# Will this change to a Trainium2 kernel pass its check?

The kernel runs 3 model parts in a row (ast, sdxl, stablelm) on the 8 cores of one Trainium2 chip. It is written with Tile and Bass and kept as a source tree under src/, which a build step joins into one file. The check builds it, runs it in the instruction-level simulator with the race detector on, and compares the outputs with a reference. The source before the change passes.

## The change

~~~diff
--- a/src/ast/attention.py
+++ b/src/ast/attention.py
@@ -33,7 +33,7 @@
         qkv.keys_queries(s, banks, source, weight, cfg.HEADS, lambda *which: cols.head_bias(i, *which), beside)
     with Section(env, f"a{i}_values") as s:
         banks = Banks(env)
-        beside = iter([lambda: None, lambda: [near() for near in Attention(s, banks, ()).near()]])
+        beside = iter([lambda: [near() for near in Attention(s, banks, ()).near()]])
         qkv.values(s, banks, source, weight, cfg.HEADS, cols.value_bias(i), beside)
     heads.exchange(env, cfg.HEADS)
     with Section(env, f"a{i}_attention") as s:
--- a/src/ast/config.py
+++ b/src/ast/config.py
@@ -6,7 +6,7 @@
 HEADS = WIDTH // HEAD // FOUR
 MINE = HEADS * HEAD
 HIDDEN = 3072 // FOUR // PART
-WARM, WARM_FAR, WARM_UP, WARM_OUT, WARM_NORM, WARM_SUM = (6, 0), (4, 1), 15, 6, 8, 4
+WARM, WARM_FAR, WARM_UP, WARM_OUT, WARM_NORM, WARM_SUM = (12, 0), (4, 1), 15, 6, 8, 4
 GATHER_WAVES = 3
 EPS = "eps5"
 ALL = ("core_a", "core_b", "hbm")
--- /dev/null
+++ b/src/common/fold.py
@@ -0,0 +1,29 @@
+from src.common.arena import Buffer
+from src.common.shapes import ALU, BF16, PART
+WIDTH = 960
+def buffers(first, last):
+    return [Buffer(f"folding{i}", [PART, WIDTH], BF16, first, last) for i in (0, 1)]
+class Fold:
+    def __init__(self, env, weight, folded, gain, bias):
+        self.env, self.weight, self.folded, self.gain, self.bias = env, weight, folded, gain, bias
+        self.unique, self.blocks = folded.shape[1], weight.shape[1]
+    def calls(self, s, cols):
+        vector, width = self.env.nc.vector, cols.stop - cols.start
+        def scaled(out, k, *needs):
+            return s.do("dve", vector.tensor_scalar, out=out, in0=self.weight[:, k, cols], scalar1=self.gain(k), scalar2=None, op0=ALU.mult, needs=needs)
+        def fold(k):
+            out, again = self.folded[:, k, cols], k + self.unique
+            if again >= self.blocks:
+                return scaled(out, k)
+            part = self.env.tile(f"folding{k % 2}")[:, :width]
+            needs = (scaled(part, again),)
+            return s.do("dve", vector.scalar_tensor_tensor, out=out, in0=self.weight[:, k, cols], scalar=self.gain(k), in1=part, op0=ALU.mult, op1=ALU.add, needs=needs)
+        return [lambda k=k: fold(k) for k in range(self.unique)]
+    def columns(self, s, out, at, count):
+        for b in range(count):
+            cols = slice(at + b * PART, at + (b + 1) * PART)
+            token = s.accumulate(out[:, b : b + 1], [(self.weight[:, k, cols], self.bias[:, k : k + 1]) for k in range(self.blocks)], mark=b == count - 1)
+        return token
+    def row(self, s, out, cols):
+        return s.accumulate(out, [(self.bias[:, k : k + 1], self.weight[:, k, cols]) for k in range(self.blocks)])
+
--- a/src/common/follow.py
+++ b/src/common/follow.py
@@ -25,30 +25,21 @@
             places, tokens = self.norm.turn(self.normed, ks, banks, applied[i])
             self.norm.spread(ks, places, tokens, banks, self.columns, self.gain, self.bias, self.pick)
 class FollowRounded(Follow):
-    def __init__(self, env, x, y, *rest, **more):
-        super().__init__(env, x, *rest, **more)
-        self.y, self.pieces = y, []
+    def __init__(self, env, x, y, normed, work, eps, columns, wave, total, pick=slice(None)):
+        super().__init__(env, x, normed, work, eps, columns, wave, None, None, pick)
+        self.y, self.repeated, self.pieces = y, total - x.shape[1], []
     def added(self, at, size, token):
         here = self.y[:, at : at + size]
         rounded = self.s.do("act", self.env.nc.scalar.copy, here, self.x[:, at : at + size], needs=(token,))
         self.norm.stats(here, rounded)
         self.pieces.append((at, size))
     def apply(self, at, end):
-        tokens = []
-        if at < self.width:
-            stop = min(end, self.width)
-            tokens.append(self.norm.apply(self.normed[:, at:stop], self.y[:, at:stop]))
-            self.first = self.first or tokens[0]
-        if end > self.width:
-            start, out = max(at, self.width), self.env.nc.vector.tensor_copy
-            tokens.append(self.s.do("dve", out, self.normed[:, start:end], self.normed[:, start - self.width : end - self.width], needs=(self.first,)))
-        return tokens
+        return [self.norm.apply(self.normed[:, at:end], self.y[:, at:end])]
     def end(self):
-        self.first, repeated = None, self.normed.shape[1] - self.width
         for i, (at, size) in enumerate(self.pieces):
-            if at + size <= repeated:
+            if at + size <= self.repeated:
                 self.norm.again(i)
-            elif at < repeated:
-                self.norm.stats(self.y[:, at:repeated])
+            elif at < self.repeated:
+                self.norm.stats(self.y[:, at : self.repeated])
         super().end()
 
--- a/src/common/mlp.py
+++ b/src/common/mlp.py
@@ -27,9 +27,10 @@
         rounds = [range(depth)] if first else source.rounds()
         begun = None if first else lambda: s.env.stream.signal(go)
         products.run(s, banks, source.tokens, jobs[first : first + BANKS], rounds, begun=begun)
-def down(s, banks, hidden, weight, depth, shares, turn):
+def down(s, banks, hidden, weight, depth, shares, turn, beside=()):
     env = s.env
     env.nc.scalar.preload_act_table_set(SOFTMAX_TABLE)
+    per = -(-len(beside) // sum(shares.waves))
     for c in range(sum(shares.waves)):
         bank = (turn + c) % BANKS
         def done(made, bank=bank, c=c):
@@ -38,6 +39,8 @@
             banks.release(bank, 1, s.do(engine, copy, shares.part(c), src, needs=(made,)))
         job = Job(weight, slice(c * PART, (c + 1) * PART), bank, done)
         products.run(s, banks, hidden.block, [job], [range(depth)], lambda k: hidden.ready[k])
+        for call in beside[c * per : (c + 1) * per]:
+            call()
 SOFTMAX_TABLE = "natural_log_exp_and_others"
 assert TOKENS == FOUR * SHARD
 
--- a/src/common/norm.py
+++ b/src/common/norm.py
@@ -38,7 +38,10 @@
         s, nc, done = self.s, self.env.nc, [None, None]
         for i, k in enumerate(ks):
             src, needs = places[k][:, pick], (tokens[i % 2],)
-            if i % 2:
+            if gain is None:
+                engine, copy = (("dve", nc.vector.tensor_copy), ("act", nc.scalar.copy))[i % 2]
+                done[i % 2] = s.do(engine, copy, out(k), src, needs=needs)
+            elif i % 2:
                 done[1] = s.do("act", nc.scalar.activation, out(k), src, ACT.Identity, bias=bias(k), scale=gain(k), needs=needs)
             else:
                 done[0] = s.do("dve", nc.vector.tensor_scalar, out=out(k), in0=src, scalar1=gain(k), scalar2=bias(k), op0=ALU.mult, op1=ALU.add, needs=needs)
--- a/src/main.py
+++ b/src/main.py
@@ -3,7 +3,7 @@
 from src.ast import config as ast_config
 from src.ast import layer as ast_layer
 from src.ast import plan as ast_plan
-from src.common import consts, heads, mlp, units
+from src.common import consts, fold, heads, mlp, units
 from src.common.arena import Arena, Buffer
 from src.common.env import Env
 from src.common.exchange import Exchange
@@ -27,6 +27,7 @@
         *consts.buffers(FIRST, LAST),
         *heads.buffers(FIRST, LAST),
         *units.buffers(FIRST, LAST),
+        *fold.buffers("s.fold", "s.up"),
         *(Buffer(f"work{i}", [PART, WORK], F32, FIRST, LAST) for i in (0, 1)),
         *ast_plan.buffers(),
         *sdxl_plan.buffers(),
@@ -41,7 +42,7 @@
         s_cols, l_cols = sdxl_weights.Vectors(env), stablelm_weights.Vectors(env)
         work = {
             **ast_layer.stages(env, lambda: sdxl_layer.first_norm(env, s_cols)),
-            **sdxl_layer.stages(env, s_cols, lambda: stablelm_layer.first_norm(env, l_cols)),
+            **sdxl_layer.stages(env, s_cols, lambda: stablelm_layer.first_norm(env, l_cols), lambda s: stablelm_layer.fold(env, s, l_cols)),
             **stablelm_layer.stages(env, l_cols),
         }
         schedule.run(env, work, {**ast_layer.loads(env), **sdxl_layer.loads(env), **stablelm_layer.loads(env)})
--- a/src/schedule.py
+++ b/src/schedule.py
@@ -1,7 +1,7 @@
 STAGES = (
     ["setup", "a0.norm", "a.vectors", "a0.qkv", "a0.attn", "s.vectors", "l.vectors", "a0.out", "a0.mnorm", "a0.up", "a0.down", "a0.sum"]
-    + ["a1.norm", "s.memory", "s.columns", "a1.qkv", "a1.attn", "s.source", "a1.out", "a1.mnorm", "a1.up", "a1.down", "a1.sum"]
-    + ["s.norm", "s.heads", "l.tables", "s.qkv", "s.attn", "s.out", "a.publish", "s.cross", "s.cout", "s.mnorm", "s.up", "a.store", "s.down", "s.sum"]
+    + ["a1.norm", "s.memory", "s.columns", "a1.qkv", "a1.attn", "s.source", "a1.out", "a1.mnorm", "a1.up", "a1.down", "s.fold", "a1.sum"]
+    + ["s.norm", "s.heads", "l.tables", "s.qkv", "s.attn", "s.out", "a.publish", "s.cross", "s.cout", "a.store", "s.mnorm", "s.up", "s.down", "s.sum"]
     + ["l.norm", "s.publish", "l.qkv", "l.attn", "l.out", "l.end"]
 )
 FIRST, LAST = STAGES[0], STAGES[-1]
--- a/src/sdxl/attention.py
+++ b/src/sdxl/attention.py
@@ -1,27 +1,51 @@
 from src.common import heads, qkv, rows
 from src.common.banks import Banks
+from src.common.fold import Fold
 from src.common.follow import FollowRounded
 from src.common.mixed import Mixed
 from src.common.quad import Quad
+from src.common.heads import SCALE
 from src.common.section import Section
 from src.common.units import Attention
 from src.sdxl import config as cfg, cross
+KEYS_QUERIES, VALUES = slice(0, 2 * cfg.MINE), slice(2 * cfg.MINE, 3 * cfg.MINE)
 def columns(env):
-    return Quad(env, "s.1", cfg.COLS, cfg.GATHER_WAVES, merged=True)
+    return Quad(env, "s.1", cfg.UNIQUE, cfg.FIRST_WAVES, merged=True)
 def follow(env, cols, before):
     quad, (x, y) = columns(env), before
-    return FollowRounded(env, x, y, env.tile("s.n1")[:], "work0", cfg.EPS, quad.mine, quad.size, lambda k: cols.col("g_a", k), lambda k: cols.col("b_a", k))
+    return FollowRounded(env, x, y, env.tile("s.n1")[:], "work0", cfg.EPS, quad.mine, quad.size, cfg.WIDTH)
 def gather(env):
     columns(env).send()
-def attend(env):
-    source, weight = columns(env), env.tile("s.wqkv")
+def folded(env, cols):
+    return Fold(env, env.tile("s.wqkv")[:], env.tile("s.wfold")[:], lambda k: cols.col("g_a", k), env.tile("s.bias16")[:])
+def fold(env, cols):
+    with Section(env, "s_fold") as s:
+        for call in folded(env, cols).calls(s, KEYS_QUERIES):
+            call()
+def biases(s, banks, fold):
+    vector, columns, row = s.env.nc.vector, s.env.tile("s.kqbias"), s.env.tile("s.vbias")
+    out = banks.flat(6)[:, : cfg.HEADS]
+    made = fold.columns(s, out, KEYS_QUERIES.start, cfg.HEADS)
+    s.do("dve", vector.tensor_copy, columns[:, 0, :], out, needs=(made,))
+    token = s.do("dve", vector.tensor_scalar_mul, columns[:, 1, :], out, SCALE)
+    out = banks.flat(7)[:1, : cfg.MINE]
+    s.do("dve", vector.tensor_copy, row[:], out, needs=(fold.row(s, out, VALUES),))
+    s.need("act", token)
+    s.need("dve", token)
+    return lambda block, part, scaled: columns[part, int(scaled), block : block + 1]
+def attend(env, cols):
+    source, weight = columns(env), env.tile("s.wfold")
     with Section(env, "s_project") as s:
-        banks = Banks(env)
-        s.warm(banks.flat(7), cfg.WARM)
-        qkv.keys_queries(s, banks, source, weight, cfg.HEADS, go="s.qkv")
+        banks, fold = Banks(env), folded(env, cols)
+        bias = biases(s, banks, fold)
+        for call in fold.calls(s, VALUES):
+            call()
+        s.warm(banks.flat(5), cfg.WARM)
+        qkv.keys_queries(s, banks, source, weight, cfg.HEADS, bias, go="s.qkv")
     with Section(env, "s_values") as s:
         banks = Banks(env)
-        qkv.values(s, banks, source, weight, cfg.HEADS, beside=iter([lambda: [near() for near in Attention(s, banks, ()).near()]]))
+        beside = iter([lambda: [near() for near in Attention(s, banks, ()).near()]])
+        qkv.values(s, banks, source, weight, cfg.HEADS, env.tile("s.vbias")[:], beside)
     heads.exchange(env, cfg.HEADS)
     with Section(env, "s_attention") as s:
         Attention(s, Banks(env), Mixed(env, "s", cfg.HEADS).outs()).run(cfg.WARM_FAR, "s.far", 1)
--- a/src/sdxl/config.py
+++ b/src/sdxl/config.py
@@ -3,13 +3,14 @@
 WIDTH = 1280
 NEXT_WIDTH = 2048
 COLS = WIDTH // PART
+UNIQUE = 768 // PART
 MEM = 128
 MEM_COLS = 2048 // PART
 HEADS = WIDTH // HEAD // FOUR
 MINE = HEADS * HEAD
 HIDDEN = 5120 // FOUR // PART
 WARM, WARM_FAR, WARM_UP, WARM_OUT, WARM_NORM, WARM_SUM = 3, (4, 1), 14, 6, 8, 4
-GATHER_WAVES = 5
+GATHER_WAVES, FIRST_WAVES = 5, 3
 EPS = "eps5"
 ALL = ("core_a", "core_b", "hbm")
 SHARDING = {
--- a/src/sdxl/layer.py
+++ b/src/sdxl/layer.py
@@ -12,22 +12,27 @@
     }
 def first_norm(env, cols):
     return attention.follow(env, cols, (env.tile("a.x")[:], env.tile("y0")[:]))
-def stages(env, cols, next_norm):
+def turn(env, cols):
+    cols.turn()
+    first = cols.at["b_a"]
+    env.nc.vector.tensor_copy(env.tile("s.bias16")[:], env.tile("s.cols")[:, first : first + cfg.COLS])
+def stages(env, cols, next_norm, next_fold):
     rows = lambda: (env.tile("y1")[:, : cfg.WIDTH], env.tile("y1.all")[:])
     return {
         "s.vectors": lambda: cols.load(),
-        "s.columns": lambda: cols.turn(),
+        "s.columns": lambda: turn(env, cols),
+        "s.fold": lambda: attention.fold(env, cols),
         "s.memory": lambda: memory.make(env),
         "s.source": lambda: memory.share(env),
         "s.heads": lambda: memory.spread(env),
         "s.norm": lambda: (attention.gather(env), enter(env, env.tile("y0"))),
-        "s.qkv": lambda: attention.attend(env),
+        "s.qkv": lambda: attention.attend(env, cols),
         "s.attn": lambda: attention.send(env),
         "s.out": lambda: attention.out(env, cols),
         "s.cross": lambda: cross.attend(env),
         "s.cout": lambda: cross.out(env, cols),
         "s.mnorm": lambda: mlp.gather(env),
-        "s.up": lambda: mlp.forward(env, cols),
+        "s.up": lambda: mlp.forward(env, cols, next_fold),
         "s.down": lambda: mlp.send(env),
         "s.sum": lambda: mlp.add(env, next_norm()),
         "s.publish": lambda: (publish.gather(env, *rows()), publish.store(env, env.outs[1], *rows())),
--- a/src/sdxl/mlp.py
+++ b/src/sdxl/mlp.py
@@ -13,7 +13,7 @@
     return Follow(env, env.tile("s.x")[:], env.tile("s.n2")[:], "work0", cfg.EPS, columns.mine, columns.size, lambda k: cols.col("g_m", k), lambda k: cols.col("b_m", k))
 def gather(env):
     Quad(env, "s.2", cfg.COLS, cfg.GATHER_WAVES).send()
-def forward(env, cols):
+def forward(env, cols, next_fold):
     source, shares = Quad(env, "s.2", cfg.COLS, cfg.GATHER_WAVES), Shares(env, "s", WAVES)
     per = cfg.HIDDEN // 2
     with Section(env, "s_mlp") as s:
@@ -25,7 +25,7 @@
             jobs.append(Job(env.tile(f"s.wgate{m // per}"), columns, bank, hidden.gelu(m, bank, cols.col("b_gate", m))))
             jobs.append(Job(env.tile(f"s.wup{m // per}"), columns, bank + 1, hidden.gate(m, bank + 1, cols.col("b_up", m))))
         mlp.up(s, banks, source, cfg.COLS, jobs, "s.up")
-        mlp.down(s, banks, hidden, env.tile("s.wdown"), cfg.HIDDEN, shares, 2 * cfg.HIDDEN)
+        mlp.down(s, banks, hidden, env.tile("s.wdown"), cfg.HIDDEN, shares, 2 * cfg.HIDDEN, next_fold(s))
 def send(env):
     Shares(env, "s", WAVES).send()
 def add(env, follow):
--- a/src/sdxl/plan.py
+++ b/src/sdxl/plan.py
@@ -38,11 +38,15 @@
         *cross(),
         Buffer("s.x", [SHARD, cfg.WIDTH], F32, "s.norm", "s.sum"),
         Buffer("s.wqkv", [PART, cfg.COLS, 3 * cfg.MINE], BF16, "a1.up", "s.qkv"),
+        Buffer("s.wfold", [PART, cfg.UNIQUE, 3 * cfg.MINE], BF16, "s.fold", "s.qkv"),
+        Buffer("s.bias16", [PART, cfg.COLS], BF16, "s.columns", "s.qkv"),
+        Buffer("s.kqbias", [PART, 2, cfg.HEADS], F32, "s.qkv", "s.qkv"),
+        Buffer("s.vbias", [1, cfg.MINE], BF16, "s.qkv", "s.qkv"),
         *(Buffer(f"s.wgate{h}", [PART, cfg.COLS, cfg.HIDDEN // 2 * PART], BF16, stage, "s.up") for h, stage in enumerate(("s.out", "s.cross"))),
         *(Buffer(f"s.wup{h}", [PART, cfg.COLS, cfg.HIDDEN // 2 * PART], BF16, stage, "s.up") for h, stage in enumerate(("s.out", "s.cross"))),
         Buffer("s.wdown", [PART, cfg.HIDDEN, cfg.WIDTH], BF16, "s.mnorm", "s.up"),
-        Buffer("s.n1", [SHARD, cfg.WIDTH], BF16, "a1.sum", "s.norm"),
-        *quad.buffers("s.1", cfg.COLS, cfg.GATHER_WAVES, "a1.sum", "s.qkv", "a1.mnorm", merged=True),
+        Buffer("s.n1", [SHARD, cfg.UNIQUE * PART], BF16, "a1.sum", "s.norm"),
+        *quad.buffers("s.1", cfg.UNIQUE, cfg.FIRST_WAVES, "a1.sum", "s.qkv", "a1.mnorm", merged=True),
         *mixed.buffers("s", cfg.HEADS, cfg.WIDTH, "s.qkv", "s.out", ("s.qkv",) * 3),
         Buffer("s.n2", [SHARD, cfg.WIDTH], BF16, "s.cout", "s.mnorm"),
         *quad.buffers("s.2", cfg.COLS, cfg.GATHER_WAVES, "s.cout", "s.up", "s.cross"),
--- a/src/stablelm/attention.py
+++ b/src/stablelm/attention.py
@@ -1,18 +1,32 @@
 from src.common.banks import Banks
+from src.common.fold import Fold
 from src.common.follow import FollowRounded
 from src.common.gathered import Gathered
+from src.common.heads import SCALE
 from src.common.section import Section
-from src.common.shapes import CORES, HEAD, PART, SHARD
+from src.common.shapes import ALU, CORES, HEAD, PART, SHARD
 from src.stablelm import config as cfg
 from src.stablelm.causal import Heads
 from src.stablelm.plan import EARLIEST, MEETINGS, ROWS
 from src.stablelm.project import BLOCKS, Projection
+def columns(env):
+    return Gathered(env, "l", cfg.UNIQUE, cfg.GATHER_WAVES)
 def follow(env, cols, before):
-    columns, (x, y) = Gathered(env, "l", cfg.COLS, cfg.GATHER_WAVES), before
-    gain, bias = (lambda k: cols.col("g_a", k)), (lambda k: cols.col("b_a", k))
-    return FollowRounded(env, x, y, env.tile("l.n")[:], "work1", cfg.EPS, columns.mine, columns.size, gain, bias, slice(1, SHARD, 2))
+    source, (x, y) = columns(env), before
+    return FollowRounded(env, x, y, env.tile("l.n")[:], "work1", cfg.EPS, source.mine, source.size, cfg.WIDTH, slice(1, SHARD, 2))
 def gather(env):
-    Gathered(env, "l", cfg.COLS, cfg.GATHER_WAVES).send(settle=True)
+    columns(env).send(settle=True)
+def folded(env, cols):
+    return Fold(env, env.tile("l.wqkv")[:], env.tile("l.wfold")[:], lambda k: cols.col("g_a", k), env.tile("l.bias16")[:])
+def fold(env, s, cols):
+    return folded(env, cols).calls(s, slice(0, 3 * cfg.MINE))
+def biases(s, banks, cols):
+    env, bias, count = s.env, s.env.tile("l.bias"), 3 * cfg.MINE // PART
+    out, at = banks.flat(7)[:, :count], cols.at["b_k"]
+    made = folded(env, cols).columns(s, out, 0, count)
+    summed = s.do("dve", env.nc.vector.tensor_tensor, out=bias[:], in0=out, in1=env.tile("l.cols")[:, at : at + count], op=ALU.add, needs=(made,))
+    token = s.do("dve", env.nc.vector.tensor_scalar_mul, env.tile("l.qbias")[:], bias[:, BLOCKS : 2 * BLOCKS], SCALE, needs=(summed,))
+    s.need("act", token)
 def share(env):
     y, width = env.tile("y1"), env.tile("s.x").shape[1]
     env.nc.vector.tensor_copy(y[:, width:], y[:, : cfg.WIDTH - width])
@@ -22,8 +36,9 @@
     outs = [mixed[i // 2][i % 2 * HEAD : (i % 2 + 1) * HEAD, :] for i in range(cfg.HEADS)]
     with Section(env, "l_attention") as s:
         banks = Banks(env)
+        biases(s, banks, cols)
         s.warm(banks.flat(0), cfg.WARM)
-        work = Projection(s, banks, cols, Gathered(env, "l", cfg.COLS, cfg.GATHER_WAVES))
+        work = Projection(s, banks, columns(env))
         heads = Heads(s, banks, work.ready, outs)
         work.run([lambda i=i: heads.scores(i) for i in (0, 1)])
         heads.run()
--- a/src/stablelm/config.py
+++ b/src/stablelm/config.py
@@ -1,13 +1,14 @@
 from src.common.shapes import CORES, HEAD, PART
 WIDTH = 2048
 COLS = WIDTH // PART
+UNIQUE = 1280 // PART
 TOKENS = 320
 SENT = 48
 HEADS = 32 // CORES
 MINE = HEADS * HEAD
 TURNED = 16
-WARM = 12
-GATHER_WAVES = 4
+WARM = 4
+GATHER_WAVES = 5
 EPS = "eps6"
 ALL = ("core_a", "core_b", "hbm")
 SHARDING = {
--- a/src/stablelm/layer.py
+++ b/src/stablelm/layer.py
@@ -3,6 +3,8 @@
     return {"l.wqkv": lambda: weights.qkv(env), "l.wo": lambda: weights.out(env)}
 def first_norm(env, cols):
     return attention.follow(env, cols, (env.tile("s.x")[:], env.tile("y1")[:, : env.tile("s.x").shape[1]]))
+def fold(env, s, cols):
+    return attention.fold(env, s, cols)
 def stages(env, cols):
     return {
         "l.vectors": lambda: cols.load(),
--- a/src/stablelm/plan.py
+++ b/src/stablelm/plan.py
@@ -25,15 +25,18 @@
     return [
         *columns.buffers("l", COLUMNS, "l.vectors", "l.tables", "l.qkv"),
         *tables(),
-        Buffer("l.n", [SHARD, cfg.WIDTH], BF16, "s.sum", "l.norm"),
-        *gathered.buffers("l", cfg.COLS, cfg.GATHER_WAVES, cfg.SENT, "s.sum", "l.qkv", "s.down"),
+        Buffer("l.n", [SHARD, cfg.UNIQUE * PART], BF16, "s.sum", "l.norm"),
+        *gathered.buffers("l", cfg.UNIQUE, cfg.GATHER_WAVES, cfg.SENT, "s.sum", "l.qkv", "s.down"),
         Buffer("l.back", [SHARD, CORES, cfg.MINE], BF16, "s.sum", "l.out"),
         Buffer("l.wqkv", [PART, cfg.COLS, 3 * cfg.MINE], BF16, "s.up", "l.qkv"),
+        Buffer("l.wfold", [PART, cfg.UNIQUE, 3 * cfg.MINE], BF16, "s.up", "l.qkv"),
+        Buffer("l.bias16", [PART, cfg.COLS], BF16, "l.tables", "l.qkv"),
+        Buffer("l.bias", [PART, 3 * cfg.MINE // PART], F32, "l.qkv", "l.qkv"),
         Buffer("l.wo", [PART, cfg.COLS, cfg.MINE], BF16, "s.up", "l.out"),
         *(Buffer(f"vt{i}", [PART, cfg.TOKENS], BF16, "l.qkv", "l.qkv") for i in (0, 1)),
         *(Buffer(f"l.flat{i}", [PART, cfg.TOKENS], BF16, "l.qkv", "l.qkv") for i in range(4)),
         *(Buffer(f"l.{n}{i}", [PART, cfg.TOKENS], BF16, "l.qkv", "l.qkv") for i in range(4) for n in ("straight", "crossed")),
-        Buffer("l.qbias", [PART, 2], F32, "l.tables", "l.qkv"),
+        Buffer("l.qbias", [PART, 2], F32, "l.qkv", "l.qkv"),
         *(Buffer(f"l.m{i}", [PART, cfg.TOKENS], BF16, "l.qkv", "l.out") for i in range(cfg.MINE // PART)),
         *(Buffer(f"l.mall{i}", [PART, CORES, cfg.TOKENS], BF16, "s.sum", "l.out") for i in range(cfg.MINE // PART)),
         *(Buffer(f"l.y{b}", [PART, cfg.MINE], BF16, "l.out", "l.end") for b, _ in enumerate(ROWS)),
--- a/src/stablelm/project.py
+++ b/src/stablelm/project.py
@@ -8,8 +8,8 @@
 BLOCKS = cfg.MINE // PART
 ORDER = (("k", 0), ("q", 0), ("k", 1), ("q", 1), ("v", 0), ("v", 1))
 class Projection:
-    def __init__(self, s, banks, cols, source):
-        self.s, self.env, self.banks, self.cols, self.source = s, s.env, banks, cols, source
+    def __init__(self, s, banks, source):
+        self.s, self.env, self.banks, self.source = s, s.env, banks, source
         self.ready = {}
     def run(self, scores):
         *most, final = self.source.rounds()
@@ -27,13 +27,13 @@
             call()
     def product(self, bank, part, begin, end):
         kind, j = ORDER[bank]
-        at, weight = "kqv".index(kind) * cfg.MINE + j * PART, self.env.tile("l.wqkv")
+        at, weight = "kqv".index(kind) * cfg.MINE + j * PART, self.env.tile("l.wfold")
         pairs = [(weight[:, k, at : at + PART], self.source.tokens(k, slice(0, SPAN))) for k in part]
         return self.s.accumulate(self.banks.flat(bank)[:, :WIDE], pairs, (), begin, end, end)
     def rotate(self, kind, j, bank, made):
         s, env, nc, n = self.s, self.env, self.env.nc, cfg.TOKENS
         flat, straight, crossed = (env.tile(f"l.{name}{bank}") for name in ("flat", "straight", "crossed"))
-        bias, scale = (self.cols.col("b_k", j), 1.0) if kind == "k" else (env.tile("l.qbias")[:, j : j + 1], SCALE)
+        bias, scale = (env.tile("l.bias")[:, j : j + 1], 1.0) if kind == "k" else (env.tile("l.qbias")[:, j : j + 1], SCALE)
         out = s.do("act", nc.scalar.activation, flat[:], self.banks.flat(bank)[:, :n], ACT.Identity, bias=bias, scale=scale, needs=(made,))
         self.banks.release(bank, 1, out)
         along = s.do("dve", nc.vector.tensor_tensor, out=straight[:], in0=flat[:], in1=env.tile("l.cos")[:], op=ALU.mult, needs=(out,))
@@ -50,7 +50,7 @@
     def values(self, j, bank, made):
         s, env, nc, n = self.s, self.env, self.env.nc, cfg.TOKENS
         vt, out = env.tile(f"vt{j}")[:, :n], self.banks.flat(bank)[:, : len(ROWS) * PART].rearrange("p (b c) -> p b c", c=PART)
-        flat = s.do("act", nc.scalar.activation, vt, self.banks.flat(bank)[:, :n], ACT.Identity, bias=self.cols.col("b_v", j), needs=(made,))
+        flat = s.do("act", nc.scalar.activation, vt, self.banks.flat(bank)[:, :n], ACT.Identity, bias=env.tile("l.bias")[:, 2 * BLOCKS + j : 2 * BLOCKS + j + 1], needs=(made,))
         def follow():
             for b, (at, size) in enumerate(ROWS):
                 turned = s.matmul(out[:size, b, :], vt[:, at : at + size], env.tile("ident")[:], needs=(flat,), mark=b == len(ROWS) - 1)
--- a/src/stablelm/rotary.py
+++ b/src/stablelm/rotary.py
@@ -1,6 +1,5 @@
 import numpy as np
 from src.common.consts import NEVER
-from src.common.heads import SCALE
 from src.common.shapes import ALU, BF16, F32, HEAD, PART, SHARD, blocks
 from src.stablelm import config as cfg
 from src.stablelm.plan import EARLIEST, WINDOW
@@ -32,7 +31,7 @@
 def tables(env, cols):
     cols.turn()
     nc, angles, turned, raw = env.nc, env.tile("l.angles"), env.tile("l.turned"), env.tile("l.raw")
-    nc.vector.tensor_scalar_mul(env.tile("l.qbias")[:], env.tile("l.cols")[:, cols.at["b_q"] : cols.at["b_q"] + 2], SCALE)
+    nc.vector.tensor_copy(env.tile("l.bias16")[:], env.tile("l.cols")[:, cols.at["b_a"] : cols.at["b_a"] + cfg.COLS])
     nc.vector.tensor_copy(env.tile("l.odd")[:], env.tile("l.odd.raw")[:])
     nc.vector.tensor_copy(env.tile("l.mask")[:], env.tile("l.masks")[:])
     nc.vector.tensor_copy(env.tile("l.rotate")[:], raw[:, :PART])
~~~

## Review

The change folds weights, narrows the gathered columns, adds tiles and moves a.store. How does Section turn needs, do, accumulate, mark and end into semaphore waits?

~~~text
$ cat -n src/common/section.py | sed -n '1,70p'
1	ENGINES = ("pe", "act", "dve", "pool")
2	class Token:
3	    def __init__(self, engine, value):
4	        self.engine, self.value = engine, value
5	class Semaphores:
6	    def __init__(self, env, sets=2):
7	        self.sets = [{e: env.tc.alloc_semaphore(f"section{i}_{e}") for e in ENGINES} for i in range(sets)]
8	        self.turn = 0
9	    def take(self):
10	        self.turn += 1
11	        return self.sets[self.turn % len(self.sets)]
12	class Section:
13	    def __init__(self, env, name):
14	        self.env, self.name, self.sems = env, name, env.semaphores.take()
15	        nc = env.nc
16	        self.queues = {"pe": nc.tensor, "act": nc.scalar, "dve": nc.vector, "pool": nc.gpsimd}
17	        self.count, self.seen, self.tiles = dict.fromkeys(ENGINES, 0), {}, {}
18	        self.last = {e: {} for e in ENGINES}
19	        self.open = {e: set() for e in ENGINES}
20	    def __enter__(self):
21	        self.done = {}
22	        self.body = self.env.tc.tile_critical(name=self.name, done=self.done)
23	        self.body.__enter__()
24	        return self
25	    def __exit__(self, *error):
26	        assert error[0] or not any(self.open.values()), f"{self.name}: the last matmul does not count"
27	        for engine in ENGINES:
28	            for name, value in self.last[engine].items():
29	                self.done.setdefault((self.sems[engine], value), []).append(self.tiles[name][:])
30	            if self.count[engine]:
31	                self.done.setdefault((self.sems[engine], self.count[engine]), [])
32	        return self.body.__exit__(*error)
33	    def need(self, engine, *tokens):
34	        for token in tokens:
35	            if token is not None and self.seen.get((engine, token.engine), 0) < token.value:
36	                self.queues[engine].wait_ge(self.sems[token.engine], token.value)
37	                self.seen[engine, token.engine] = token.value
38	    def touch(self, engine, aps):
39	        for ap in aps:
40	            name = getattr(getattr(ap, "tensor", None), "name", None)
41	            if name in self.env.arena.by_tensor:
42	                self.tiles[name] = self.env.arena.by_tensor[name]
43	                self.open[engine].add(name)
44	    def mark(self, engine, instruction):
45	        instruction.then_inc(self.sems[engine], 1)
46	        self.count[engine] += 1
47	        for name in self.open[engine]:
48	            self.last[engine][name] = self.count[engine]
49	        self.open[engine].clear()
50	        return Token(engine, self.count[engine])
51	    def do(self, engine, call, *args, needs=(), **kwargs):
52	        if engine == "pool" and self.count[engine]:
53	            needs = (*needs, Token(engine, self.count[engine]))
54	        self.need(engine, *needs)
55	        self.touch(engine, (*args, *kwargs.values()))
56	        return self.mark(engine, call(*args, **kwargs))
57	    def matmul(self, out, lhs, rhs, start=True, stop=True, needs=(), mark=False):
58	        self.need("pe", *needs)
59	        self.touch("pe", (out, lhs, rhs))
60	        instruction = self.env.nc.tensor.matmul(out, lhsT=lhs, rhs=rhs, start=start, stop=stop)
61	        return self.mark("pe", instruction) if mark else None
62	    def accumulate(self, out, pairs, needs=(), start=True, stop=True, mark=True):
63	        last, token = len(pairs) - 1, None
64	        for i, (lhs, rhs) in enumerate(pairs):
65	            token = self.matmul(out, lhs, rhs, start and i == 0, stop and i == last, needs if i == 0 else (), mark and i == last)
66	        return token
67	    def warm(self, out, count, needs=()):
68	        zeros = self.env.tile("zeros")
69	        for i in range(count):
70	            self.matmul(out, zeros[:, : out.shape[0]], zeros[:, : out.shape[1]], needs=needs, mark=i == count - 1)
~~~

The stage list decides the life of each buffer and the moment of each load. How does src/schedule.py run work and loads, and where do the loads start?

~~~text
$ cat -n src/schedule.py | sed -n '1,44p'
1	STAGES = (
2	    ["setup", "a0.norm", "a.vectors", "a0.qkv", "a0.attn", "s.vectors", "l.vectors", "a0.out", "a0.mnorm", "a0.up", "a0.down", "a0.sum"]
3	    + ["a1.norm", "s.memory", "s.columns", "a1.qkv", "a1.attn", "s.source", "a1.out", "a1.mnorm", "a1.up", "a1.down", "a1.sum"]
4	    + ["s.norm", "s.heads", "l.tables", "s.qkv", "s.attn", "s.out", "a.publish", "s.cross", "s.cout", "s.mnorm", "s.up", "a.store", "s.down", "s.sum"]
5	    + ["l.norm", "s.publish", "l.qkv", "l.attn", "l.out", "l.end"]
6	)
7	FIRST, LAST = STAGES[0], STAGES[-1]
8	SIGNALS = ["a0.far", "a0.out", "a0.up", "a1.far", "a1.up", "s.qkv", "s.far", "s.out", "s.up"]
9	LOADS = {
10	    "a0.wqkv": None,
11	    "a0.wo0": "a0.far",
12	    "a0.wo1": "a0.far",
13	    "a0.wup": "a0.far",
14	    "a0.wdown": "a0.far",
15	    "a1.wqkv": "a0.up",
16	    "s.wckv": "a0.up",
17	    "a1.wo0": "a1.far",
18	    "a1.wo1": "a1.far",
19	    "a1.wup": "a1.far",
20	    "a1.wdown": "a1.far",
21	    "s.wqkv": "a1.up",
22	    "s.wo0": "s.qkv",
23	    "s.wo1": "s.far",
24	    "s.wo2": "s.far",
25	    "s.wcq0": "s.far",
26	    "s.wcq1": "s.out",
27	    "s.wco": "s.out",
28	    "s.wgate0": "s.out",
29	    "s.wup0": "s.out",
30	    "s.wgate1": "s.out",
31	    "s.wup1": "s.out",
32	    "s.wdown": "s.up",
33	    "l.wqkv": "s.up",
34	    "l.wo": "s.up",
35	}
36	def run(env, work, loads):
37	    assert set(work) == set(STAGES), set(work) ^ set(STAGES)
38	    assert set(loads) == set(LOADS), set(loads) ^ set(LOADS)
39	    for stage in STAGES:
40	        with env.nc.named_scope(stage):
41	            work[stage]()
42	            for name, go in LOADS.items():
43	                if env.arena.buffers[name].first == stage:
44	                    env.stream.load(name.replace(".", "_"), loads[name](), go)
~~~

The order of buffers is set in src/main.py, that of stages in src/schedule.py. Which buffers are handed to the arena and in what order?

~~~text
$ cat -n src/main.py | sed -n '1,47p'
1	from contextlib import ExitStack
2	from src import schedule
3	from src.ast import config as ast_config
4	from src.ast import layer as ast_layer
5	from src.ast import plan as ast_plan
6	from src.common import consts, heads, mlp, units
7	from src.common.arena import Arena, Buffer
8	from src.common.env import Env
9	from src.common.exchange import Exchange
10	from src.common.norm import WORK
11	from src.common.shapes import F32, PART
12	from src.common.stream import Stream
13	from src.schedule import FIRST, LAST, STAGES
14	from src.sdxl import config as sdxl_config
15	from src.sdxl import layer as sdxl_layer
16	from src.sdxl import plan as sdxl_plan
17	from src.sdxl import weights as sdxl_weights
18	from src.stablelm import config as stablelm_config
19	from src.stablelm import layer as stablelm_layer
20	from src.stablelm import plan as stablelm_plan
21	from src.stablelm import weights as stablelm_weights
22	SBUF_BYTES = 212_800
23	def input_shard_spec():
24	    return {**ast_config.SHARDING, **sdxl_config.SHARDING, **stablelm_config.SHARDING}
25	def all_buffers():
26	    return [
27	        *consts.buffers(FIRST, LAST),
28	        *heads.buffers(FIRST, LAST),
29	        *units.buffers(FIRST, LAST),
30	        *(Buffer(f"work{i}", [PART, WORK], F32, FIRST, LAST) for i in (0, 1)),
31	        *ast_plan.buffers(),
32	        *sdxl_plan.buffers(),
33	        *stablelm_plan.buffers(),
34	    ]
35	def tile_stack_ast_sdxl_stablelm_kernel(tc, ins, outs):
36	    with ExitStack() as stack:
37	        env = Env(tc, ins, outs)
38	        env.arena = Arena(tc, stack, all_buffers(), STAGES, SBUF_BYTES)
39	        env.exchange, env.stream = Exchange(env), Stream(env, schedule.SIGNALS)
40	        tc.nc.scalar.preload_act_table_set(mlp.SOFTMAX_TABLE)
41	        s_cols, l_cols = sdxl_weights.Vectors(env), stablelm_weights.Vectors(env)
42	        work = {
43	            **ast_layer.stages(env, lambda: sdxl_layer.first_norm(env, s_cols)),
44	            **sdxl_layer.stages(env, s_cols, lambda: stablelm_layer.first_norm(env, l_cols)),
45	            **stablelm_layer.stages(env, l_cols),
46	        }
47	        schedule.run(env, work, {**ast_layer.loads(env), **sdxl_layer.loads(env), **stablelm_layer.loads(env)})
~~~

In src/schedule.py lines 39-44 a load is emitted after the work of the stage where its buffer begins. The changed s.up work folds l.wqkv, whose first stage is s.up. Hazards: (1) l.wqkv read before its load; (2) arena size; (3) unordered fold reads; (4) gather shapes; (5) bank reuse. How does stream.load issue and wait?

~~~text
$ cat -n src/common/stream.py | sed -n '1,20p'
1	RING = 8
2	class Stream:
3	    def __init__(self, env, signals):
4	        self.env, self.turn, self.signals, self.given = env, 0, signals, 0
5	        self.ring = [env.tc.alloc_semaphore(f"stream{i}") for i in range(RING)]
6	        self.go = env.tc.alloc_semaphore("stream_go")
7	    def signal(self, name):
8	        assert self.signals[self.given] == name, (self.signals[self.given], name)
9	        self.env.nc.tensor.sem_inc(self.go, 1)
10	        self.given += 1
11	    def load(self, name, loads, go=None):
12	        queue, arrived = self.env.nc.sync, self.ring[self.turn % RING]
13	        self.turn += 1
14	        tiles = {view.tensor.name: self.env.arena.by_tensor[view.tensor.name] for view, _ in loads}
15	        with self.env.tc.tile_critical(name="load_" + name, done={(arrived, 16 * len(loads)): [t[:] for t in tiles.values()]}):
16	            self.last = self.env.tc.active_crit_inst
17	            if go:
18	                queue.wait_ge(self.go, self.signals.index(go) + 1)
19	            for view, source in loads:
20	                queue.dma_start(out=view, in_=source).then_inc(arrived, 16)
~~~

Whether the folds of l.wqkv stand inside the s.up section depends on the layout of sdxl mlp.forward. Where does the section of s.up begin and end around mlp.up and mlp.down?

~~~text
$ cat -n src/sdxl/mlp.py | sed -n '1,32p'
1	from src.common import mlp
2	from src.common.banks import Banks
3	from src.common.follow import Follow
4	from src.common.quad import Quad
5	from src.common.products import Job
6	from src.common.section import Section
7	from src.common.shapes import PART
8	from src.common.shares import Shares
9	from src.sdxl import config as cfg
10	from src.sdxl.plan import WAVES
11	def follow(env, cols):
12	    columns = Quad(env, "s.2", cfg.COLS, cfg.GATHER_WAVES)
13	    return Follow(env, env.tile("s.x")[:], env.tile("s.n2")[:], "work0", cfg.EPS, columns.mine, columns.size, lambda k: cols.col("g_m", k), lambda k: cols.col("b_m", k))
14	def gather(env):
15	    Quad(env, "s.2", cfg.COLS, cfg.GATHER_WAVES).send()
16	def forward(env, cols):
17	    source, shares = Quad(env, "s.2", cfg.COLS, cfg.GATHER_WAVES), Shares(env, "s", WAVES)
18	    per = cfg.HIDDEN // 2
19	    with Section(env, "s_mlp") as s:
20	        banks = Banks(env)
21	        s.warm(banks.flat(0), cfg.WARM_UP)
22	        hidden, jobs = mlp.Hidden(s, banks, env.tile("s.hid")), []
23	        for m in range(cfg.HIDDEN):
24	            bank, columns = 2 * m % mlp.BANKS, slice(m % per * PART, (m % per + 1) * PART)
25	            jobs.append(Job(env.tile(f"s.wgate{m // per}"), columns, bank, hidden.gelu(m, bank, cols.col("b_gate", m))))
26	            jobs.append(Job(env.tile(f"s.wup{m // per}"), columns, bank + 1, hidden.gate(m, bank + 1, cols.col("b_up", m))))
27	        mlp.up(s, banks, source, cfg.COLS, jobs, "s.up")
28	        mlp.down(s, banks, hidden, env.tile("s.wdown"), cfg.HIDDEN, shares, 2 * cfg.HIDDEN)
29	def send(env):
30	    Shares(env, "s", WAVES).send()
31	def add(env, follow):
32	    Shares(env, "s", WAVES).add(env.tile("s.x")[:], env.tile("s.bdown")[:], follow, warm=(cfg.WARM_SUM, cfg.WARM_NORM))
~~~

The common mlp code runs the up and down products. Where is the s.up stream signal given, and where would the calls beside stand?

~~~text
$ cat -n src/common/mlp.py | sed -n '1,42p'
1	from src.common import products
2	from src.common.products import Job
3	from src.common.quad import FOUR, TOKENS
4	from src.common.shapes import ACT, ALU, PART, SHARD
5	BANKS = 8
6	class Hidden:
7	    def __init__(self, s, banks, tile):
8	        self.s, self.env, self.banks, self.tile, self.ready = s, s.env, banks, tile, {}
9	    def block(self, m):
10	        return self.tile[:, m, :]
11	    def gelu(self, m, bank, bias):
12	        def done(made):
13	            token = self.s.do("act", self.env.nc.scalar.activation, self.block(m), self.banks.flat(bank)[:, :TOKENS], ACT.Gelu_apprx_tanh, bias=bias, needs=(made,))
14	            self.ready[m] = (token,)
15	            self.banks.release(bank, 1, token)
16	        return done
17	    def gate(self, m, bank, bias):
18	        def done(made):
19	            here, nc = self.block(m), self.env.nc
20	            needs = (made, *self.ready[m])
21	            token = self.s.do("dve", nc.vector.scalar_tensor_tensor, out=here, in0=self.banks.flat(bank)[:, :TOKENS], scalar=bias, in1=here, op0=ALU.add, op1=ALU.mult, needs=needs)
22	            self.ready[m] = (token,)
23	            self.banks.release(bank, 1, token)
24	        return done
25	def up(s, banks, source, depth, jobs, go):
26	    for first in range(0, len(jobs), BANKS):
27	        rounds = [range(depth)] if first else source.rounds()
28	        begun = None if first else lambda: s.env.stream.signal(go)
29	        products.run(s, banks, source.tokens, jobs[first : first + BANKS], rounds, begun=begun)
30	def down(s, banks, hidden, weight, depth, shares, turn):
31	    env = s.env
32	    env.nc.scalar.preload_act_table_set(SOFTMAX_TABLE)
33	    for c in range(sum(shares.waves)):
34	        bank = (turn + c) % BANKS
35	        def done(made, bank=bank, c=c):
36	            src = banks.flat(bank)[:, :TOKENS].rearrange("p (s t) -> p s t", t=SHARD)
37	            engine, copy = (("dve", env.nc.vector.tensor_copy), ("act", env.nc.scalar.copy))[c % 2]
38	            banks.release(bank, 1, s.do(engine, copy, shares.part(c), src, needs=(made,)))
39	        job = Job(weight, slice(c * PART, (c + 1) * PART), bank, done)
40	        products.run(s, banks, hidden.block, [job], [range(depth)], lambda k: hidden.ready[k])
41	SOFTMAX_TABLE = "natural_log_exp_and_others"
42	assert TOKENS == FOUR * SHARD
~~~

Is there any earlier writer or reader of the l.wqkv or s.wqkv tiles before the s.up work ends?

~~~text
$ grep -rnE wqkv src
src/sdxl/layer.py:8:        "s.wqkv": lambda: weights.qkv(env),
src/sdxl/plan.py:40:        Buffer("s.wqkv", [PART, cfg.COLS, 3 * cfg.MINE], BF16, "a1.up", "s.qkv"),
src/sdxl/attention.py:17:    source, weight = columns(env), env.tile("s.wqkv")
src/sdxl/weights.py:8:    tile = env.tile("s.wqkv")
src/schedule.py:10:    "a0.wqkv": None,
src/schedule.py:15:    "a1.wqkv": "a0.up",
src/schedule.py:21:    "s.wqkv": "a1.up",
src/schedule.py:33:    "l.wqkv": "s.up",
src/ast/layer.py:4:    parts = (("wqkv", weights.qkv), ("wup", weights.up), ("wdown", weights.down))
src/ast/plan.py:13:        Buffer(f"{a}.wqkv", [PART, cfg.COLS, 3, cfg.MINE], BF16, first, f"{a}.qkv"),
src/ast/attention.py:26:    source, weight = columns(env, i), env.tile(f"a{i}.wqkv")[:].rearrange("p k j c -> p k (j c)")
src/ast/weights.py:9:    tile = env.tile(f"a{i}.wqkv")
src/stablelm/layer.py:3:    return {"l.wqkv": lambda: weights.qkv(env), "l.wo": lambda: weights.out(env)}
src/stablelm/project.py:30:        at, weight = "kqv".index(kind) * cfg.MINE + j * PART, self.env.tile("l.wqkv")
src/stablelm/plan.py:31:        Buffer("l.wqkv", [PART, cfg.COLS, 3 * cfg.MINE], BF16, "s.up", "l.qkv"),
src/stablelm/weights.py:7:    tile = env.tile("l.wqkv")
~~~

The s_mlp section, src/sdxl/mlp.py lines 19-28, encloses mlp.down, and the grep over src/ shows no l.wqkv writer before the load. Where in lib do the simulator and its stubs name a check of uninitialized reads?

~~~text
$ grep -rnE '([Uu]ninitiali[sz]ed|poison|NaN-fill|stomp|overwritten by)' lib/concourse
(library or docs, not printed)
~~~

The s.1 quad is narrowed and the shapes of its waves follow UNIQUE and FIRST_WAVES. Do the rounds, sizes and sends of src/common/quad.py hold for 6 blocks in 3 waves?

~~~text
$ cat -n src/common/quad.py | sed -n '1,41p'
1	from src.common.arena import Buffer
2	from src.common.shapes import BF16, PART, SHARD
3	FOUR = 4
4	TOKENS = FOUR * SHARD
5	AXES = ("core_b", "hbm")
6	def buffers(tag, cols, waves, first, last, free, merged=False):
7	    size = cols // waves
8	    shape = [PART, size, FOUR, SHARD] if merged else [PART, FOUR, size, SHARD]
9	    return [
10	        b
11	        for i in range(waves)
12	        for b in (
13	            Buffer(f"{tag}.qs{i}", [PART, size, SHARD], BF16, first, last),
14	            Buffer(f"{tag}.q{i}", shape, BF16, free, last),
15	        )
16	    ]
17	class Quad:
18	    def __init__(self, env, tag, cols, waves, merged=False):
19	        self.env, self.size, self.waves = env, cols // waves, waves
20	        assert self.size * waves == cols
21	        self.sent = [env.tile(f"{tag}.qs{i}") for i in range(waves)]
22	        self.all = [env.tile(f"{tag}.q{i}")[:] for i in range(waves)]
23	        if merged:
24	            self.all = [tile.rearrange("p k s t -> p s k t") for tile in self.all]
25	        self.merged = merged
26	    def mine(self, k):
27	        return self.sent[k // self.size][:, k % self.size, :]
28	    def pieces(self, tile):
29	        return [tile[:, n, :] for n in range(self.size)] if self.merged else [tile.rearrange("p k t -> p (k t)")]
30	    def send(self):
31	        pairs = [
32	            (dst, lambda _, src=src: self.pieces(src[:]), lambda k, dst=dst: self.pieces(dst[:, k]))
33	            for dst, src in zip(self.all, self.sent)
34	        ]
35	        self.env.exchange.among_four(pairs)
36	        for dst, src in zip(self.all, self.sent):
37	            self.env.nc.vector.tensor_copy(dst[:, 0], src[:])
38	    def rounds(self):
39	        return [range(at, at + self.size) for at in range(0, self.size * self.waves, self.size)]
40	    def tokens(self, k):
41	        return self.all[k // self.size][:, :, k % self.size, :]
~~~

The narrowed l columns are sent by Gathered. Do its rounds and counts hold for 10 blocks in 5 waves?

~~~text
$ cat -n src/common/gathered.py | sed -n '1,27p'
1	from src.common.arena import Buffer
2	from src.common.shapes import BF16, CORES, PART
3	def buffers(tag, cols, waves, sent, first, last, free):
4	    size = cols // waves
5	    return [
6	        b
7	        for i in range(waves)
8	        for b in (
9	            Buffer(f"{tag}.hs{i}", [PART, size, sent], BF16, first, last),
10	            Buffer(f"{tag}.h{i}", [PART, CORES, size, sent], BF16, free, last),
11	        )
12	    ]
13	class Gathered:
14	    def __init__(self, env, tag, cols, waves):
15	        self.env, self.size, self.waves = env, cols // waves, waves
16	        assert self.size * waves == cols
17	        self.sent = [env.tile(f"{tag}.hs{i}") for i in range(waves)]
18	        self.every = [env.tile(f"{tag}.h{i}") for i in range(waves)]
19	    def mine(self, k):
20	        return self.sent[k // self.size][:, k % self.size, :]
21	    def send(self, settle=False):
22	        flat = "p r k t -> p r (k t)", "p k t -> p (k t)"
23	        self.env.exchange.gather([(dst[:].rearrange(flat[0]), src[:].rearrange(flat[1])) for dst, src in zip(self.every, self.sent)], settle)
24	    def rounds(self):
25	        return [range(at, at + self.size) for at in range(0, self.size * self.waves, self.size)]
26	    def tokens(self, k, cores, t=slice(None)):
27	        return self.every[k // self.size][:, cores, k % self.size, t]
~~~

The quad and gathered sizes divide evenly. The simulator stub lib/concourse/bass_interp_rust.pyi names check_uninitialized_reads at line 453. What does it say of reads of memory unwritten or held by another tensor?

~~~text
$ cat -n lib/concourse/bass_interp_rust.pyi | sed -n '425,500p'
(library or docs, not printed)
~~~

The simulator stub states that a read of unwritten bytes, or of bytes last written through another tensor, raises by default. The check has a default of True in its stub, yet the kernel or build could turn it off. Does any line in src/ set check_uninitialized_reads or write weight tiles with a memset?

~~~text
$ grep -rnE '(check_uninit|can_read_uninit|memset|prealloc)' src
src/sdxl/memory.py:22:    nc.vector.memset(k[HEAD : HEAD + 1], 1.0)
src/sdxl/memory.py:23:    nc.vector.memset(v[:, :, HEAD:], 1.0)
src/common/consts.py:21:    nc.vector.memset(env.tile("ones")[:], 1.0)
src/common/consts.py:22:    nc.vector.memset(env.tile("zeros")[:], 0.0)
src/common/consts.py:24:        nc.vector.memset(env.tile(name)[:], value)
src/common/heads.py:18:    zeroed = [s.do("dve", env.nc.vector.memset, env.tile(name)[HEAD:], 0.0) for name in KEYS]
src/common/heads.py:20:        s.do("dve", env.nc.vector.memset, query(env, i)[HEAD:], 0.0)
src/common/heads.py:29:        env.nc.vector.memset(query(env, i)[HEAD : HEAD + 1, :], 0.0)
~~~

The grep over src/ shows no check_uninitialized_reads and memsets of ones, zeros and other tiles, not of l.wqkv. Arena size stays not fully summed. The order of work and load in src/schedule.py puts the fold reads of l.wqkv before its DMA. Does the check report that read?

## Verdict

1. The change adds fold calls to mlp.down, inside section s_mlp of stage s.up (src/sdxl/mlp.py 19-28). They read l.wqkv and write l.wfold.
2. Before, the reader of l.wqkv was Projection (src/stablelm/project.py 30), in l.qkv, after the load.
3. src/schedule.py 39-44 runs work[stage]() first and then emits the loads whose buffer begins at that stage. l.wqkv still begins at s.up (src/stablelm/plan.py 31), so its DMA is emitted after s_mlp. The grep for wqkv shows no earlier writer. The fold calls carry no wait on the DMA, and Tile likely orders the load after them as a write after a read. s.wqkv differs: it begins at a1.up, and s.fold follows a1.down.
4. No cycle is seen: the s.up signal comes from mlp.up inside s_mlp (src/common/mlp.py 28), before the load waits for it.
5. The simulator stub says that reading unwritten bytes, or bytes of another tensor, raises by default; no line in src/ turns this off.
6. Quad divides 6 by 3 and Gathered 10 by 5, so their asserts hold. Still open: the whole arena sum against 212800, bank reuse, the a.store move, and a build refusal of an unwritten read; each is weighed as less likely.
7. The first fold of l.wqkv is therefore likely to stop the simulator as a bad read.

Forecast: bad read.

## The check

~~~text
tile_stack_ast_sdxl_stablelm.py: 49 modules, 2031 lines
E   concourse.bass_interp.WorkerFailure: Worker process crashed during simulation: 5 (exit code 1), 6 (exit code 1), 7 (exit code 1), 8 (exit code 1)
E   Worker 5 raised RuntimeError: Attempt to read data for sbuf tensor l_wqkv_24119 (id: 189) accessed memory that's potentially conflicting with
E     - s_wcq1_20098 (debug: Some(OpDebugInfo(OpDebugInfoData { op_name: None, tensorizer_id: None, filename: Some("tile_stack_ast_sdxl_stablelm.py"), lineno: Some(77), bass_funcname: Some("common_arena__Arena.tile"), kernel_name: Some("test_tile_stack_ast_sdxl_stablelm:timed_kernel/s.out"), 
E    [len(self.mem_ids) = 231]
E   caused by RuntimeError: in instruction I-24139: OpDebugInfo(OpDebugInfoData { op_name: None, tensorizer_id: None, filename: Some("tile_stack_ast_sdxl_stablelm.py"), lineno: Some(143), bass_funcname: Some("common_section__Section.do"), kernel_name: Some("test_tile_stack_ast_sdxl_stablelm:timed_kernel/s.up"), 
E   (The other workers' errors are in this exception's `raised`, and on stderr.)
1 failed
~~~

## Finding the cause

The check stopped in stage s.up at a read of l_wqkv whose bytes were last written through s_wcq1, as the emission order implies. A likely cure begins l.wqkv at s.mnorm. Which lines use the stream or the sync queue, so that ring order can be judged?

~~~text
$ grep -rnE '(stream\.|nc\.sync|\.last\b)' src
src/sdxl/weights.py:28:        env.stream.load("s_vectors", self.loads + rows, "a0.out")
src/schedule.py:44:                    env.stream.load(name.replace(".", "_"), loads[name](), go)
src/common/norm.py:14:        self.last = self.s.do("dve", self.env.nc.vector.bn_stats, out=self.slot(), in_=view, needs=needs)
src/common/norm.py:17:        self.last = self.s.do("dve", self.env.nc.vector.tensor_copy, self.slot(), src, needs=(self.last,))
src/common/norm.py:21:        both = s.do("dve", nc.vector.bn_aggr, out=self.work[: self.rows, MEAN : MEAN + 2], in_=stats, needs=(self.last,))
src/common/section.py:18:        self.last = {e: {} for e in ENGINES}
src/common/section.py:28:            for name, value in self.last[engine].items():
src/common/section.py:48:            self.last[engine][name] = self.count[engine]
src/common/units.py:88:                self.env.stream.signal(go)
src/common/units.py:109:            self.env.stream.signal(go)
src/common/arena.py:6:        self.first, self.last = first, last
src/common/arena.py:14:    spans = {b.name: (number[b.first], number[b.last]) for b in buffers}
src/common/stream.py:12:        queue, arrived = self.env.nc.sync, self.ring[self.turn % RING]
src/common/stream.py:16:            self.last = self.env.tc.active_crit_inst
src/common/mlp.py:28:        begun = None if first else lambda: s.env.stream.signal(go)
src/common/rows.py:19:                env.stream.signal(go)
src/common/consts.py:19:    nc.sync.dma_start(out=raw[:], in_=table[:, :])
src/common/mixed.py:22:        self.whole, self.last = [env.tile(f"{tag}.mf{p}") for p in range(self.pairs)], env.tile(f"{tag}.ms")
src/common/mixed.py:29:        last = self.last[:], self.sent[-1], lambda j: [self.last[j % 2 * HEAD : (j % 2 + 1) * HEAD, j // 2, :]]
src/common/mixed.py:33:        return early, [(self.last[:, m, :], self.weight[-1][:, m, :]) for m in range(FOUR // 2)]
src/common/exchange.py:13:        self.env, self.last, self.sent = env, None, 0
src/common/exchange.py:17:        order = tc.issue_after(self.last.ins) if behind else nullcontext()
src/common/exchange.py:24:                self.last = group.wait_inc(arrived, counts[i], acquire=[dst for dst, _ in wave], block_collective=held)
src/common/exchange.py:53:                self.last = group.wait_inc(arrived, sum(mask.bit_count() for mask in engines.values()), acquire=[target])
src/common/exchange.py:55:        with self.env.tc.issue_after(self.env.stream.last):
src/common/exchange.py:58:                    work(self.env.nc.sync)
src/common/exchange.py:63:            tc.issue_after(self.last.ins),
src/common/qkv.py:29:    products.run(s, banks, source.tokens, jobs, source.rounds(), beside=beside, begun=go and (lambda: env.stream.signal(go)))
src/ast/layer.py:25:    env.nc.sync.dma_start(out=env.tile("a.xin")[:], in_=env.ins["ast_x"][:, :])
src/ast/weights.py:24:        self.first.start(self.env.nc.sync)
src/ast/weights.py:38:        env.stream.load("a_vectors", self.rest.loads + rows)
src/stablelm/weights.py:18:        env.stream.load("l_vectors", self.loads + rotary.sources(env), "a0.out")
~~~

Which stages bound the l.wqkv, l.wo and s.wdown buffers in the changed src/?

~~~text
$ grep -rnE '("s.mnorm"|"s.cout"|"s.up"|"s.fold")' src
src/main.py:30:        *fold.buffers("s.fold", "s.up"),
src/sdxl/layer.py:24:        "s.fold": lambda: attention.fold(env, cols),
src/sdxl/layer.py:33:        "s.cout": lambda: cross.out(env, cols),
src/sdxl/layer.py:34:        "s.mnorm": lambda: mlp.gather(env),
src/sdxl/layer.py:35:        "s.up": lambda: mlp.forward(env, cols, next_fold),
src/sdxl/mlp.py:27:        mlp.up(s, banks, source, cfg.COLS, jobs, "s.up")
src/sdxl/plan.py:23:        Buffer("s.wco", [PART, cfg.COLS, cfg.WIDTH], BF16, "s.out", "s.cout"),
src/sdxl/plan.py:31:        *(Buffer(f"s.cm{h}", [PART, cfg.COLS // 2, SHARD], BF16, "s.cross", "s.cout") for h in (0, 1)),
src/sdxl/plan.py:41:        Buffer("s.wfold", [PART, cfg.UNIQUE, 3 * cfg.MINE], BF16, "s.fold", "s.qkv"),
src/sdxl/plan.py:45:        *(Buffer(f"s.wgate{h}", [PART, cfg.COLS, cfg.HIDDEN // 2 * PART], BF16, stage, "s.up") for h, stage in enumerate(("s.out", "s.cross"))),
src/sdxl/plan.py:46:        *(Buffer(f"s.wup{h}", [PART, cfg.COLS, cfg.HIDDEN // 2 * PART], BF16, stage, "s.up") for h, stage in enumerate(("s.out", "s.cross"))),
src/sdxl/plan.py:47:        Buffer("s.wdown", [PART, cfg.HIDDEN, cfg.WIDTH], BF16, "s.mnorm", "s.up"),
src/sdxl/plan.py:51:        Buffer("s.n2", [SHARD, cfg.WIDTH], BF16, "s.cout", "s.mnorm"),
src/sdxl/plan.py:52:        *quad.buffers("s.2", cfg.COLS, cfg.GATHER_WAVES, "s.cout", "s.up", "s.cross"),
src/sdxl/plan.py:53:        Buffer("s.hid", [PART, cfg.HIDDEN, quad.TOKENS], BF16, "s.up", "s.up"),
src/sdxl/plan.py:54:        *shares.buffers("s", WAVES, "s.mnorm", "s.sum"),
src/sdxl/attention.py:22:    with Section(env, "s_fold") as s:
src/schedule.py:3:    + ["a1.norm", "s.memory", "s.columns", "a1.qkv", "a1.attn", "s.source", "a1.out", "a1.mnorm", "a1.up", "a1.down", "s.fold", "a1.sum"]
src/schedule.py:4:    + ["s.norm", "s.heads", "l.tables", "s.qkv", "s.attn", "s.out", "a.publish", "s.cross", "s.cout", "a.store", "s.mnorm", "s.up", "s.down", "s.sum"]
src/schedule.py:8:SIGNALS = ["a0.far", "a0.out", "a0.up", "a1.far", "a1.up", "s.qkv", "s.far", "s.out", "s.up"]
src/schedule.py:32:    "s.wdown": "s.up",
src/schedule.py:33:    "l.wqkv": "s.up",
src/schedule.py:34:    "l.wo": "s.up",
src/stablelm/plan.py:31:        Buffer("l.wqkv", [PART, cfg.COLS, 3 * cfg.MINE], BF16, "s.up", "l.qkv"),
src/stablelm/plan.py:32:        Buffer("l.wfold", [PART, cfg.UNIQUE, 3 * cfg.MINE], BF16, "s.up", "l.qkv"),
src/stablelm/plan.py:35:        Buffer("l.wo", [PART, cfg.COLS, cfg.MINE], BF16, "s.up", "l.out"),
~~~

If the tensor engine waited, ahead of giving the s.up signal, for the arrival of a load that itself waits for that signal, neither could go on. Which lines of the docs describe the waits of a critical body on the done entries?

~~~text
$ grep -rnE '(done=|tile_critical.*done|first access|first use)' docs
(library or docs, not printed)
~~~

src/common/exchange.py line 55 places sync-queue work after stream.last, the latest load. What does that code send, and would an earlier l.wqkv load delay it behind the s.up wait?

~~~text
$ cat -n src/common/exchange.py | sed -n '10,77p'
10	RING = 48
11	class Exchange:
12	    def __init__(self, env):
13	        self.env, self.last, self.sent = env, None, 0
14	    def send(self, waves, kind, pattern, settle=False, behind=False):
15	        tc = self.env.tc
16	        targets = [dst for wave in waves for dst, _ in wave]
17	        order = tc.issue_after(self.last.ins) if behind else nullcontext()
18	        with order, tc.collective(replica_groups=EVERYONE, shared_outs=targets, sems=len(waves)) as group:
19	            counts = []
20	            for arrived, wave in zip(group.sems, waves):
21	                counts.append(sum(group.remote_dma_broadcast_einops(dst, src, remote_sem=arrived, **{kind: pattern}) for dst, src in wave))
22	            for i, (arrived, wave) in enumerate(zip(group.sems, waves)):
23	                held = settle and i == len(waves) - 1
24	                self.last = group.wait_inc(arrived, counts[i], acquire=[dst for dst, _ in wave], block_collective=held)
25	    def gather(self, pairs, settle=False, behind=False):
26	        self.send([[pair] for pair in pairs], "repeat", "R p f -> S p R f", settle, behind)
27	    def swap(self, waves):
28	        self.send(waves, "rearrange", "R p S f -> S p R f")
29	    def among_four(self, waves):
30	        self.point_to_point("four", PEERS, [(dst[:, 1:], source, lambda _, k, place=place: place(k)) for dst, source, place in waves])
31	    def to_owners(self, waves):
32	        self.point_to_point("owners", OWNERS, [(dst, source, lambda rank, _, place=place: place(rank % FOUR)) for dst, source, place in waves])
33	    def across(self, waves):
34	        self.point_to_point("across", OPPOSITE, [(dst, lambda _, src=src: [src], lambda *_, dst=dst: [dst]) for dst, src in waves])
35	    def point_to_point(self, kind, engines, waves):
36	        tc, targets = self.env.tc, [target for target, _, _ in waves]
37	        self.sent += 1
38	        sems = RING if self.sent == 1 else len(waves)
39	        with tc.collective(replica_groups=EVERYONE, shared_outs=targets, sems=sems, stream=(kind, self.sent)) as group:
40	            mine = group.sems[-len(waves) :]
41	            for arm in tc.SwitchCoreId([mybir.EngineType.Pool]):
42	                rank = arm.logical % CORES
43	                for arrived, (_, source, place) in zip(mine, waves):
44	                    transfers = []
45	                    for k, mask in engines.items():
46	                        there = logical_to_physical_core_id(arm.logical - rank + (rank ^ k), arm.node_id_4)
47	                        assert mask & get_dma_mask_from_physical(arm.pa.phys, there) == mask
48	                        core = CoreAddress.from_physical(there)
49	                        pieces = [([src], [bass.Dst(dst, rid=core.rid, pnc=core.pnc, write_sem=arrived.sem)]) for src, dst in zip(source(k), place(rank, k), strict=True)]
50	                        transfers.append(bass.RemoteDMATransfer(dma_engine_mask=mask, pieces=pieces))
51	                    group.remote_dma_fused(transfers)
52	            for arrived, target in zip(mine, targets):
53	                self.last = group.wait_inc(arrived, sum(mask.bit_count() for mask in engines.values()), acquire=[target])
54	    def on_first(self, work):
55	        with self.env.tc.issue_after(self.env.stream.last):
56	            for arm in self.env.tc.SwitchCoreId([mybir.EngineType.SP]):
57	                if arm.logical % CORES == 0:
58	                    work(self.env.nc.sync)
59	    def to_first(self, pairs):
60	        tc, targets = self.env.tc, [dst for dst, _ in pairs]
61	        self.sent += 1
62	        with (
63	            tc.issue_after(self.last.ins),
64	            tc.collective(replica_groups=EVERYONE, shared_outs=targets, sems=len(pairs), stream=("first", self.sent)) as group,
65	        ):
66	            for arm in tc.SwitchCoreId([mybir.EngineType.Pool]):
67	                rank = arm.logical % CORES
68	                chip = [logical_to_physical_core_id(arm.logical - rank + r, arm.node_id_4) for r in range(CORES)]
69	                masks = [get_dma_mask_from_physical(core, chip[0]) for core in chip]
70	                first = CoreAddress.from_physical(chip[0])
71	                if not rank:
72	                    group.wait_entry_barrier(synchronizes=[])
73	                for arrived, (dst, src) in zip(group.sems, pairs):
74	                    if rank:
75	                        group.remote_dma(dst[:, rank - 1, :], src, remote_sem=arrived, pid=first.pnc, routing_id=first.rid, dma_engine_mask=masks[rank])
76	                    else:
77	                        group.wait_inc(arrived, sum(mask.bit_count() for mask in masks[1:]), acquire=[dst])
~~~

The docs grep pointed to lines 118-160 of 02-tile.md, on the done entries. When do the engines of a section with done wait for a tile's load: at the entry or at their own first use?

~~~text
$ cat -n docs/trainium-docs/programming-models/02-tile.md | sed -n '147,176p'
(library or docs, not printed)
~~~

exchange.py line 55 places sync work behind the latest load; a.store stands before s.mnorm. Ring order of the loads is kept. Does beginning l.wqkv at s.mnorm cure the read?

The message names a read of l_wqkv in stage s.up, issued by Section.do, on bytes last written through s_wcq1. src/schedule.py lines 39-44 run a stage's work before they emit the loads of the buffers that begin there. In src/stablelm/plan.py line 31 l.wqkv begins at s.up, so its DMA is emitted after section s_mlp. The change passes next_fold(s) to mlp.down at src/sdxl/mlp.py line 28, and those folds read l.wqkv within s_mlp. At that moment the DMA has not been emitted, no wait leads to it, and the bytes are those left by an older tile. s.wdown, read in the same section, begins at s.mnorm, and its load is therefore emitted first with the same s.up signal. Beginning l.wqkv at s.mnorm as well puts its load ahead of the folds.

~~~diff
--- a/src/stablelm/plan.py
+++ b/src/stablelm/plan.py
@@ -28,7 +28,7 @@
         Buffer("l.n", [SHARD, cfg.UNIQUE * PART], BF16, "s.sum", "l.norm"),
         *gathered.buffers("l", cfg.UNIQUE, cfg.GATHER_WAVES, cfg.SENT, "s.sum", "l.qkv", "s.down"),
         Buffer("l.back", [SHARD, CORES, cfg.MINE], BF16, "s.sum", "l.out"),
-        Buffer("l.wqkv", [PART, cfg.COLS, 3 * cfg.MINE], BF16, "s.up", "l.qkv"),
+        Buffer("l.wqkv", [PART, cfg.COLS, 3 * cfg.MINE], BF16, "s.mnorm", "l.qkv"),
         Buffer("l.wfold", [PART, cfg.UNIQUE, 3 * cfg.MINE], BF16, "s.up", "l.qkv"),
         Buffer("l.bias16", [PART, cfg.COLS], BF16, "l.tables", "l.qkv"),
         Buffer("l.bias", [PART, 3 * cfg.MINE // PART], F32, "l.qkv", "l.qkv"),
~~~

The load of l.wqkv is emitted behind s.wdown and before s_mlp; the first fold waits for its arrival, and the signal for it comes earlier from the tensor engine. The check likely passes. The remaining risk is the arena limit, whose sum was not worked out.

~~~text
tile_stack_ast_sdxl_stablelm.py: 49 modules, 2031 lines
Relative error of output 0 in the simulator: 3.861e-03
Relative error of output 1 in the simulator: 4.842e-03
Relative error of output 2 in the simulator: 5.010e-03
1 passed
~~~

## Why

src/schedule.py runs a stage's work before it emits the loads of the buffers that begin at that stage. The change let mlp.down, inside section s_mlp of stage s.up, fold l.wqkv, while src/stablelm/plan.py still began l.wqkv at s.up, so its load was emitted after those reads. The failing run stopped in s.up on a read of l_wqkv that conflicted with s_wcq1. With only the buffer's first stage set to s.mnorm, the check passed; that edit puts the load ahead of s_mlp and also lengthens the buffer's span, and no run separates the two. To carry away: l.wqkv failed when read by the work of the stage where its buffer began, and held, before the change and in the version that passed, when its buffer began at an earlier stage than its first reader.

Read before the verdict: src/common/section.py:1-70, src/schedule.py:1-44, src/main.py:1-47, src/common/stream.py:1-20, src/sdxl/mlp.py:1-32, src/common/mlp.py:1-42, src/common/quad.py:1-41, src/common/gathered.py:1-27, lib/concourse/bass_interp_rust.pyi:425-500.
